# Will this change to a Trainium2 kernel pass its check?

The kernel runs 3 model parts in a row (ditl, mixerb, mamba370) on the 8 cores of one Trainium2 chip. It is written with Tile and Bass and kept as a source tree under src/, which a build step joins into one file. The check builds it, runs it in the instruction-level simulator with the race detector on, and compares the outputs with a reference. The source before the change passes.

## The change

~~~diff
--- a/src/ditl/finish.py
+++ b/src/ditl/finish.py
@@ -15,9 +15,9 @@
     v.tensor_tensor(g("x2")[:], f32(k, bank, 256), t.mrows[:, GATE2, :], ALU.mult).then_inc(k.DVE, 1)
     v.wait_ge(k.DVE, d0 + 1)
     v.scalar_tensor_tensor(g("y0")[:], g("x2")[:], 1.0, g("xb2")[:], ALU.mult, ALU.add, accum_out=g("yss")[:, 0:1]).then_inc(k.DVE, 1)
-    c.dve = c.y0 = d0 + 2
+    c.dve = c.y0[half] = d0 + 2
     c.bank[bank] = (k.DVE, d0 + 1)
 def send(k, c, half):
-    k.pool.wait_ge(k.DVE, c.y0)
+    k.pool.wait_ge(k.DVE, c.y0[half])
     exchange.spread_rows(k, c, getattr(k.t, f"y0f{half}")[:], getattr(k.t, f"y0{half}")[:], f"y0{half}")
 
--- a/src/mixerb/token_mix.py
+++ b/src/mixerb/token_mix.py
@@ -4,7 +4,7 @@
 from src.mixerb import config as cfg
 UP_AT = (1, 2, 3)
 PARTS = ((0, 512), (512, 256))
-def emit(k, c, b, x, x_arrival):
+def emit(k, c, b, x, x_arrival, x_first):
     t, p, p0, a0 = k.t, k.pe, c.pe, c.act
     wtu, wtd = getattr(t, f"wtu{b}"), getattr(t, f"wtd{b}")
     tile = lambda a, i: a[:].rearrange("p (q i) c -> p i q c", i=2)[:, i]
@@ -35,9 +35,13 @@
                 p.wait_ge(*c.bank[4 + 2 * i + (c0 > 0)])
                 p.matmul(acc(i, c0, n), lhsT=t.id[:], rhs=tile(x, i)[:, q:q + n // 256, :], start=True, stop=False)
     wait(k, p, cfg.l_tok(b))
-    residual()
+    if x_first:
+        residual()
     p.wait_ge(getattr(k.X, f"th{b}"), exchange.ARRIVED)
-    up(0), up(1), up(2), down(0), down(1), down(2)
+    up(0), up(1), up(2)
+    if not x_first:
+        residual()
+    down(0), down(1), down(2)
     k.act.wait_ge(k.DVE, c.vcolM)
     for j in range(3):
         k.act.wait_ge(k.PE, p0 + UP_AT[j])
--- a/src/schedule.py
+++ b/src/schedule.py
@@ -20,13 +20,13 @@
 ARRIVALS = ["first", "modA", "modB", "mix1a", "mix1b", "mix0a", "mix0b", "h21", "h20", "rs1a", "rs1b", "rs0a", "rs0b", "y01", "y00",
             "th0", "th1", "c0a", "c0b", "c1a", "c1b", "xn0", "xn1", "xT", "ba", "bb", "y2"]
 CREDITS = ["rows"]
-GATES = ["modA", "mix1b", "h21"]
+GATES = ["modA", "mix1b", "h21", "c0b"]
 def all_loads(k, pid):
     block0, block1 = mcfg.loads(k)
     return dcfg.loads(k, pid) + block0 + block1[:2] + bcfg.loads(k, pid) + block1[2:]
 def emit(k):
     c = start_counts(k)
-    c.wcu, c.turned1 = [0, 0], [0] * 4
+    c.wcu, c.y0, c.turned1 = [0, 0], [0, 0], [0] * 4
     t = k.t
     static = all_loads(k, 0)
     k.at = stream.table([len(b) for b in static])
@@ -47,7 +47,8 @@
     load(mcfg.FIRST, mcfg.l_down(0), "h21")
     x = mixer(k, c)
     k.sp.wait_ge(k.X.th0, ARRIVED)
-    stream.issue(k, k.sp, bundles, mcfg.l_down(0), len(bundles))
+    stream.issue(k, k.sp, bundles, mcfg.l_down(0), mcfg.l_down(1))
+    load(mcfg.l_down(1), len(bundles), "c0b")
     mamba(k, c, x)
     e = k.pool
     for n in ("first", "y01", "y00", "xn1", "y2"):
@@ -135,13 +136,13 @@
     oproj.project(k, c, 0, 0, 7, (2, 3))
     oproj.project(k, c, 0, 1, 7, (2, 3))
     finish.emit(k, c, 1, 1)
-    finish.send(k, c, 1)
 def mixer(k, c):
     t = k.t
     x, sums, full, arrival = t.y01[:96, :], t.yss1[:96, :], t.y0f1, k.X.y01
     for b in mcfg.BLOCKS:
         token_norm.emit(k, c, b, x, sums, 3)
         if b == 0:
+            finish.send(k, c, 1)
             mfold.bias(k, c, 0, 5)
             mfold.gain(k, c, 0)
             oproj.owner(k, c, 0, 6)
@@ -155,7 +156,7 @@
             bfold.vectors(k, c, 4)
             bfold.diagonals(k, c)
             bfold.weights(k, c)
-        token_mix.emit(k, c, b, full, arrival)
+        token_mix.emit(k, c, b, full, arrival, x_first=b == 1)
         if b == 1:
             exchange.await_credits(k, "rows")
         warm.spin(k, c, 7, 2)
~~~

## Review

The change splits the weight loads at a new gate c0b, delays finish.send and moves residual. What does src/schedule.py hold on the loads, gates and the order of emits on each engine?

~~~text
$ cat -n src/schedule.py | sed -n '1,80p'
1	from src.common import exchange, setup, stream, warm
2	from src.common.arena import end_of
3	from src.common.exchange import ARRIVED, LEFT
4	from src.common.kit import ALU, start_counts
5	from src.ditl import attention, config as dcfg, finish, mlp, modulation as mod, norm1, norm2, oproj, plan as dplan, qkv
6	from src.mamba370 import config as bcfg, conv, decay, fold as bfold, gate, link, mix, out as bout, plan as bplan, rms
7	from src.mixerb import channel_mlp, channel_norm, config as mcfg, fold as mfold, plan as mplan, token_mix, token_norm
8	RA = (0, dplan.MODULATION)
9	RL = (0, bplan.LATE)
10	RT = (6144, mplan.ROWS)
11	RO = (end_of(RA), dplan.OUT)
12	RF = (RO[0], bplan.FADES)
13	R0 = (end_of(RO), setup.REGION + dplan.WEIGHTS + dplan.SMALL)
14	R1 = (end_of(R0), dplan.EARLY)
15	RM = (end_of(R0), mplan.ACTS)
16	R2 = (max(end_of(R1), end_of(RM)), dplan.of_half(1) + dplan.of_half(0))
17	R3 = (end_of(R2), dplan.RESULT + mplan.WEIGHTS + bplan.WEIGHTS)
18	RB = (R2[0], bplan.ACTS)
19	REGIONS = [RA, RL, RT, RO, RF, R0, R1, RM, R2, R3, RB]
20	ARRIVALS = ["first", "modA", "modB", "mix1a", "mix1b", "mix0a", "mix0b", "h21", "h20", "rs1a", "rs1b", "rs0a", "rs0b", "y01", "y00",
21	            "th0", "th1", "c0a", "c0b", "c1a", "c1b", "xn0", "xn1", "xT", "ba", "bb", "y2"]
22	CREDITS = ["rows"]
23	GATES = ["modA", "mix1b", "h21"]
24	def all_loads(k, pid):
25	    block0, block1 = mcfg.loads(k)
26	    return dcfg.loads(k, pid) + block0 + block1[:2] + bcfg.loads(k, pid) + block1[2:]
27	def emit(k):
28	    c = start_counts(k)
29	    c.wcu, c.turned1 = [0, 0], [0] * 4
30	    t = k.t
31	    static = all_loads(k, 0)
32	    k.at = stream.table([len(b) for b in static])
33	    stream.issue(k, k.act, static, 0, dcfg.ON_ACT)
34	    stream.issue(k, k.sp, static, dcfg.ON_ACT, dcfg.L_WMA)
35	    pid = k.sp.partition_id()
36	    bundles = all_loads(k, pid)
37	    def load(first, last, behind):
38	        k.sp.wait_ge(getattr(k.L, behind), LEFT)
39	        stream.issue(k, k.sp, bundles, first, last)
40	    stream.issue(k, k.sp, bundles, dcfg.L_WMA, dcfg.L_WV)
41	    ditl_front(k, c)
42	    k.sp.wait_ge(k.DVE, c.ident)
43	    load(dcfg.L_WV, dcfg.L_WDN, "modA")
44	    load(dcfg.L_WDN, dcfg.END, "mix1b")
45	    ditl_back(k, c)
46	    k.sp.wait_ge(k.PE, c.mod_read)
47	    load(mcfg.FIRST, mcfg.l_down(0), "h21")
48	    x = mixer(k, c)
49	    k.sp.wait_ge(k.X.th0, ARRIVED)
50	    stream.issue(k, k.sp, bundles, mcfg.l_down(0), len(bundles))
51	    mamba(k, c, x)
52	    e = k.pool
53	    for n in ("first", "y01", "y00", "xn1", "y2"):
54	        e.wait_ge(getattr(k.X, n), ARRIVED)
55	    e.wait_ge(k.sent, c.sent)
56	    e.wait_ge(k.D.rows, LEFT)
57	    e.wait_ge(k.DVE, c.dve)
58	    e.wait_ge(k.ACT, c.act)
59	    e.wait_ge(k.PE, c.pe)
60	    e.nop().then_inc(k.end, 1)
61	    stored = {"y0f1": "y01", "y0f0": "y00", "y1f": "xn1", "y2f": "y2"}
62	    done = {(getattr(k.X, x), ARRIVED): [getattr(t, n)[:]] for n, x in stored.items()}
63	    done[(k.end, 1)] = [getattr(t, n)[:] for n in vars(t) if n not in stored] + [k.banks[:]]
64	    return done
65	def ditl_front(k, c):
66	    t = k.t
67	    setup.first(k, c)
68	    exchange.gather_slots(k, c, t.heard[:2], t.mhalf[:2], "first")
69	    setup.rest(k, c)
70	    mod.silu_cond(k, c)
71	    norm1.stats_on_act(k, c, 0)
72	    norm1.stats(k, c, 1)
73	    g = c.pool
74	    norm1.stats(k, c, 2)
75	    norm1.scale(k, c, 0, g - 1, k.act, ALU.add)
76	    norm1.scale(k, c, 1, g, k.act)
77	    norm1.stats(k, c, 3)
78	    mod.product(k, c, t.wmA, 2, dcfg.L_WMA, 4)
79	    at = c.pe
80	    mod.columns(k, c, dcfg.L_WMA, t.vrowA2[:], t.vcolA[:, 8:10], 5)
~~~

In the second half of src/schedule.py the change moves finish.send behind token_norm and passes x_first. In which order do the calls there stand around the moved lines?

~~~text
$ cat -n src/schedule.py | sed -n '81,160p'
81	    k.dve.wait_ge(k.DVE, c.dve)
82	    mod.send(k, c, t.mineA, t.mA, t.vcolA[:, dcfg.BMA:dcfg.BMA + 2], 4, at, "modA")
83	    warm.spin(k, c, 2, 7)
84	    norm1.scale(k, c, 2, g + 1, None)
85	    norm1.scale(k, c, 3, g + 2, k.act)
86	    norm1.copy_on_dve(k, c, 2)
87	    mod.columns(k, c, dcfg.L_VB, t.vrowB[:], t.vcolB[:, 0:22], 5)
88	    c.vcolB = c.dve
89	    warm.spin(k, c, 2, 7)
90	    norm1.modulate(k, c)
91	    qkv.keys_and_queries(k, c)
92	    qkv.values(k, c, (0,))
93	    attention.scores(k, c, 1)
94	    qkv.values(k, c, (1, 2, 3))
95	    attention.weigh(k, c, 1, second_modulation, qkv.copy_values)
96	    oproj.project(k, c, 1, 0, 5, (0, 1))
97	    oproj.project(k, c, 1, 1, 4, (2, 3))
98	def second_modulation(k, c):
99	    t = k.t
100	    mod.product(k, c, t.wmB, 4, dcfg.L_WMB, 0)
101	    c.mod_read = c.pe
102	    mod.columns(k, c, dcfg.L_WMB, t.vrowB2[:], t.vcolB[:, 22:26], 1)
103	    k.dve.wait_ge(k.DVE, c.dve)
104	    mod.send(k, c, t.mineB, t.mB, t.vcolB[:, dcfg.BMB:dcfg.BMB + 4], 0, c.mod_read, "modB")
105	def ditl_back(k, c):
106	    bfold.constants(k, c)
107	    oproj.own_rows(k, c, 1, 7)
108	    own = c.pe
109	    qkv.queries(k, c)
110	    mod.gathered(k, c)
111	    warm.spin(k, c, 2, 0)
112	    mod.along_rows(k, c, mod.GATE1, 1)
113	    c.rows1 = (k.ACT, c.act)
114	    oproj.prepare(k, c, 1, 7, own, c.rows1)
115	    oproj.owner(k, c, 1, 4)
116	    mod.along_rows(k, c, mod.SCALE2, 6)
117	    c.rows_norm = (k.ACT, c.act)
118	    norm2.statistics(k, c, 1, 2)
119	    norm2.emit(k, c, 1, 2, 5)
120	    attention.prepare(k, c, 0)
121	    oproj.own_rows(k, c, 0, 5)
122	    oproj.prepare(k, c, 0, 5, c.pe, c.rows1)
123	    mod.along_rows(k, c, mod.GATE2, 6)
124	    c.rows2 = (k.ACT, c.act)
125	    finish.prepare(k, c, 1)
126	    attention.transposes(k, c)
127	    warm.spin(k, c, 3, 5)
128	    mlp.up(k, c, 1, (2, 3))
129	    hid = c.hid
130	    attention.results(k, c, 0)
131	    mlp.down(k, c, 1, 0, hid, (0, 1))
132	    mlp.down(k, c, 1, 1, hid, (4, 5))
133	    mfold.columns(k, c, 6)
134	    mfold.token_rows(k, c, 0, 2)
135	    oproj.project(k, c, 0, 0, 7, (2, 3))
136	    oproj.project(k, c, 0, 1, 7, (2, 3))
137	    finish.emit(k, c, 1, 1)
138	    finish.send(k, c, 1)
139	def mixer(k, c):
140	    t = k.t
141	    x, sums, full, arrival = t.y01[:96, :], t.yss1[:96, :], t.y0f1, k.X.y01
142	    for b in mcfg.BLOCKS:
143	        token_norm.emit(k, c, b, x, sums, 3)
144	        if b == 0:
145	            mfold.bias(k, c, 0, 5)
146	            mfold.gain(k, c, 0)
147	            oproj.owner(k, c, 0, 6)
148	            norm2.statistics(k, c, 0, 2)
149	            norm2.emit(k, c, 0, 2, 7)
150	            finish.prepare(k, c, 0)
151	        else:
152	            mlp.down(k, c, 0, 0, c.hid0, (2, 3))
153	            mfold.bias(k, c, 1, 5)
154	            mfold.gain(k, c, 1)
155	            bfold.vectors(k, c, 4)
156	            bfold.diagonals(k, c)
157	            bfold.weights(k, c)
158	        token_mix.emit(k, c, b, full, arrival)
159	        if b == 1:
160	            exchange.await_credits(k, "rows")
~~~

The change moves residual in src/mixerb/token_mix.py behind the up products for block 0. Which banks, semaphores and counts does the unchanged file set for residual, up and down?

~~~text
$ cat -n src/mixerb/token_mix.py | sed -n '1,80p'
1	from src.common import exchange
2	from src.common.kit import ACT, wide
3	from src.common.stream import wait
4	from src.mixerb import config as cfg
5	UP_AT = (1, 2, 3)
6	PARTS = ((0, 512), (512, 256))
7	def emit(k, c, b, x, x_arrival):
8	    t, p, p0, a0 = k.t, k.pe, c.pe, c.act
9	    wtu, wtd = getattr(t, f"wtu{b}"), getattr(t, f"wtd{b}")
10	    tile = lambda a, i: a[:].rearrange("p (q i) c -> p i q c", i=2)[:, i]
11	    acc = lambda i, c0, n: wide(k, 4 + 2 * i, 768)[:, c0:c0 + n]
12	    def up(j):
13	        if j < 2:
14	            p.wait_ge(*c.bank[2 * j])
15	            p.wait_ge(*c.bank[2 * j + 1])
16	        else:
17	            p.wait_ge(k.ACT, a0 + 1)
18	        for i in range(2):
19	            for c0, n in PARTS:
20	                q = c0 // 256
21	                mm = p.matmul(wide(k, 2 * (j % 2), 768)[:, c0:c0 + n], lhsT=wtu[:, i, j * 128:j * 128 + 128], rhs=tile(t.hA, i)[:, q:q + n // 256, :], start=i == 0, stop=i == 1)
22	        mm.then_inc(k.PE, 1)
23	    def down(j):
24	        p.wait_ge(k.ACT, a0 + 1 + j)
25	        for i in range(2):
26	            for c0, n in PARTS:
27	                mm = p.matmul(acc(i, c0, n), lhsT=wtd[:, j, i * 128:i * 128 + 128], rhs=t.tg[:, j, c0:c0 + n], start=False, stop=j == 2)
28	            if j == 2 or i == 1:
29	                mm.then_inc(k.PE, 1)
30	    def residual():
31	        p.wait_ge(x_arrival, exchange.ARRIVED)
32	        for i in range(2):
33	            for c0, n in PARTS:
34	                q = c0 // 256
35	                p.wait_ge(*c.bank[4 + 2 * i + (c0 > 0)])
36	                p.matmul(acc(i, c0, n), lhsT=t.id[:], rhs=tile(x, i)[:, q:q + n // 256, :], start=True, stop=False)
37	    wait(k, p, cfg.l_tok(b))
38	    residual()
39	    p.wait_ge(getattr(k.X, f"th{b}"), exchange.ARRIVED)
40	    up(0), up(1), up(2), down(0), down(1), down(2)
41	    k.act.wait_ge(k.DVE, c.vcolM)
42	    for j in range(3):
43	        k.act.wait_ge(k.PE, p0 + UP_AT[j])
44	        col = cfg.PER_BLOCK * b + cfg.BTU + j
45	        k.act.activation(t.tg[:, j, :], wide(k, 2 * (j % 2), 768), ACT.Gelu_apprx_tanh, bias=t.vcolM[:, col:col + 1]).then_inc(k.ACT, 1)
46	    c.pe, c.act = p0 + 7, a0 + 3
47	    c.acc = p0 + 6
48	    c.bank[0] = c.bank[1] = (k.ACT, a0 + 3)
49	    c.bank[2] = c.bank[3] = (k.ACT, a0 + 2)
~~~

Lines 7 to 49 of src/mixerb/token_mix.py show waits on c.bank, ACT counts, x_arrival and th{b} and no increment in residual. How do the semaphores in k.L and spread_rows work in src/common/exchange.py?

~~~text
$ cat -n src/common/exchange.py | sed -n '1,80p'
1	ARRIVED = LEFT = 16
2	CREDITS = 16
3	ROWS = "R (S a) c -> S (R a) c"
4	SPREAD = "R (m a) c -> S (R a) m c"
5	SLOTS = "R p m -> S p R m"
6	def send(k, c, out, src, name, **pattern):
7	    local = getattr(k.L, name, None)
8	    c.sent += 16 * (local is None)
9	    k.pool.remote_dma_broadcast_einops(out, src, remote_sem=getattr(k.X, name), local_sem=local or k.sent, **pattern)
10	def scatter_tile(k, c, out, src, name):
11	    send(k, c, out, src, name, rearrange=ROWS)
12	def spread_rows(k, c, out, src, name):
13	    send(k, c, out, src, name, repeat=SPREAD, sizes={"a": 16})
14	def gather_slots(k, c, out, src, name):
15	    send(k, c, out, src, name, repeat=SLOTS)
16	def credit(k, name):
17	    k.pool.remote_sem_update_broadcast(getattr(k.C, name), getattr(k.D, name))
18	def await_credits(k, name):
19	    k.pool.wait_ge(getattr(k.C, name), CREDITS)
~~~

Lines 139 to 160 of src/schedule.py show the mixer loop over mcfg.BLOCKS. Which bundles lie from l_down(0) to l_down(1) and behind, and which tiles do they fill, in src/mixerb/config.py?

~~~text
$ cat -n src/mixerb/config.py | sed -n '1,80p'
1	from src.ditl import config as before
2	from src.ditl.config import chunks, rows
3	EPS = 1e-6
4	BLOCKS = (0, 1)
5	BTU, BTD, GC, BC, BUP, PER_BLOCK = 0, 3, 5, 11, 17, 20
6	FIRST = before.END
7	L_VEC = FIRST + 2
8	SECOND = FIRST + 4
9	END = SECOND + 6
10	def l_tok(b):
11	    return (FIRST, SECOND)[b]
12	def l_up(b):
13	    return (FIRST + 1, SECOND + 1)[b]
14	def l_down(b):
15	    return (FIRST + 3, SECOND + 5)[b]
16	def loads(k):
17	    t = k.t
18	    vec, out = [], []
19	    for b in BLOCKS:
20	        g = lambda n: k.ins[f"mixerb_{n}{b}"]
21	        r = PER_BLOCK * b
22	        for at, n, src in ((BTU, 3, g("b_tu")), (BTD, 2, g("b_td")), (GC, 6, g("g_c")), (BC, 6, g("b_c")), (BUP, 3, k.ins[f"mixerb_b_c{b}up"])):
23	            vec.append((t.vrowM[r + at:r + at + n, :], rows(src)))
24	        row = lambda src: src.rearrange("(o c) -> o c", o=1)
25	        vec += [(t.trow[:, 2 * b, :], row(g("g_t"))), (t.trow[:, 2 * b + 1, :], row(g("b_t")))]
26	        vec.append((getattr(t, f"bcd{b}")[:], k.ins[f"mixerb_b_c{b}down"].rearrange("(o c) -> o c", o=1)))
27	        out += [
28	            [(getattr(t, f"wtu{b}")[:], chunks(g("w_tu"))), (getattr(t, f"wtd{b}")[:], chunks(g("w_td")))],
29	            [(getattr(t, f"wcu{b}")[:], chunks(k.ins[f"mixerb_w_c{b}up"]))],
30	            [(getattr(t, f"wcd{b}")[:], chunks(k.ins[f"mixerb_w_c{b}down"]))],
31	        ]
32	    return out[:2] + [vec] + out[2:3], out[3:]
~~~

Where do the channel exchange c0b and the readers of the late weights stand in mixer and mamba?

~~~text
$ cat -n src/schedule.py | sed -n '159,238p'
159	        if b == 1:
160	            exchange.await_credits(k, "rows")
161	        warm.spin(k, c, 7, 2)
162	        channel_norm.emit(k, c, b)
163	        warm.spin(k, c, 2, 2)
164	        channel_mlp.emit(k, c, b)
165	        if b == 0:
166	            mlp.up(k, c, 0, (4, 5))
167	            c.hid0 = c.hid
168	            mfold.token_rows(k, c, 1, 2)
169	        else:
170	            mlp.down(k, c, 0, 1, c.hid0, (4, 5))
171	        channel_mlp.owner(k, c, b, 3)
172	        if b == 0:
173	            k.pool.wait_ge(k.PE, c.pe)
174	            exchange.credit(k, "rows")
175	        x, sums = getattr(t, f"xn{b}")[:], getattr(t, f"xss{b}")[:]
176	        full, arrival = (t.xA, t.y1f)[b], getattr(k.X, f"xn{b}")
177	        if b == 0:
178	            channel_mlp.send(k, c, b, full)
179	    return x
180	def mamba(k, c, x):
181	    t = k.t
182	    c.projected, c.kept, c.tapped, c.tanh, c.gated, c.gz, c.spread, c.faded = ({} for _ in range(8))
183	    put, get, (v0, v1) = bcfg.PUT, bcfg.GET, bcfg.VAL
184	    rms.emit(k, c, x, t.xss1[:, 1:2], 3, 4)
185	    channel_mlp.send(k, c, 1, t.y1f)
186	    bout.residual(k, c, x)
187	    bfold.rates(k, c)
188	    finish.emit(k, c, 0, 6)
189	    finish.send(k, c, 0)
190	    warm.spin(k, c, 8, 1)
191	    decay.columns(k, c)
192	    conv.project(k, c, put)
193	    decay.rows(k, c)
194	    conv.project(k, c, get)
195	    conv.project(k, c, v0)
196	    conv.keep_on_act(k, c, put)
197	    decay.exponential(k, c)
198	    conv.keep_on_act(k, c, get)
199	    decay.softplus(k, c)
200	    conv.taps(k, c, put)
201	    conv.taps(k, c, get)
202	    conv.project(k, c, v1)
203	    gate.project(k, c, 0)
204	    decay.running(k, c)
205	    decay.spread(k, c, 5)
206	    decay.negative(k, c)
207	    conv.keep_on_dve(k, c, v0)
208	    conv.keep_on_dve(k, c, v1)
209	    conv.tanh(k, c, 0, conv.BANK[put], c.tapped[put])
210	    conv.tanh(k, c, 1, conv.BANK[get], c.tapped[get])
211	    conv.silu(k, c, t.sT[:, put, :], 0, conv.BANK[put])
212	    conv.silu(k, c, t.sT[:, get, :], 1, conv.BANK[get])
213	    ready = c.dve
214	    gate.tanh(k, c, 0)
215	    gate.silu(k, c, 0)
216	    decay.fades(k, c, 0, 5)
217	    decay.spread(k, c, 6)
218	    conv.taps(k, c, v0)
219	    conv.taps(k, c, v1)
220	    decay.fades(k, c, 0, 6)
221	    link.product(k, c, 1, ready)
222	    link.quarter(k, c, 1)
223	    decay.mask_second(k, c, 5)
224	    conv.tanh(k, c, 2, conv.BANK[v0], c.tapped[v0])
225	    conv.tanh(k, c, 3, conv.BANK[v1], c.tapped[v1])
226	    conv.silu(k, c, t.sT[:, v0, :], 2, conv.BANK[v0])
227	    conv.silu(k, c, t.sT[:, v1, :], 3, conv.BANK[v1])
228	    ready = c.dve
229	    gate.project(k, c, 1)
230	    decay.fades(k, c, 1, 5)
231	    decay.mask_second(k, c, 6)
232	    link.transposes(k, c, 2, ready)
233	    decay.fades(k, c, 1, 6)
234	    link.link(k, c, 0)
235	    link.values(k, c, 2)
236	    gate.tanh(k, c, 1)
237	    link.link(k, c, 1)
238	    gate.silu(k, c, 1)
~~~

Index SECOND+5 is the last bundle, wcd1. The hazards are the order of cpart reads by the c0b send at the end, and the wait on wcd1. Where does src/mixerb/channel_mlp.py wait on l_down(1) and touch cpart?

~~~text
$ cat -n src/mixerb/channel_mlp.py | sed -n '1,70p'
1	from src.common import exchange
2	from src.common.kit import ACT, ALU, f32, wide
3	from src.common.ownersum import emit as ownersum_emit
4	from src.common.stream import wait
5	from src.mixerb import channel_norm, config as cfg
6	PARTS = ((0, 512), (512, 256))
7	FIRST = (6, 0)
8	UP_AT, DOWN_AT = ((1, 2, 3), (7, 8, 9)), (5, 10)
9	GELU_AT, ROWS_AT = ((1, 2, 3), (6, 7, 8)), (5, 9)
10	def emit(k, c, b):
11	    t, p, p0, a0, d0 = k.t, k.pe, c.pe, c.act, c.dve
12	    wcu, wcd, bias = getattr(t, f"wcu{b}"), getattr(t, f"wcd{b}"), getattr(t, f"bupf{b}")
13	    def up(i, m):
14	        w = 3 * i + m
15	        p.wait_ge(*(c.bank[4 + w] if w < 2 else (k.ACT, a0 + GELU_AT[(w - 2) // 3][(w - 2) % 3])))
16	        for kk in range(6):
17	            mm = p.matmul(f32(k, 4 + w % 2, 128), lhsT=wcu[:, kk, m * 128:m * 128 + 128], rhs=t.chT[:, kk, i, :], start=kk == 0, stop=kk == 5)
18	        mm.then_inc(k.PE, 1)
19	    def down(i):
20	        for m in range(3):
21	            p.wait_ge(k.ACT, a0 + GELU_AT[i][m])
22	            for n, (c0, w) in enumerate(PARTS):
23	                if m == 0:
24	                    p.wait_ge(*c.bank[FIRST[i] + n])
25	                mm = p.matmul(wide(k, FIRST[i], 768)[:, c0:c0 + w], lhsT=t.chid[:, i, m, :], rhs=wcd[:, m, c0:c0 + w], start=m == 0, stop=m == 2)
26	                if m == 2:
27	                    mm.then_inc(k.PE, 1)
28	    def gelus(i):
29	        for m in range(3):
30	            k.act.wait_ge(k.PE, p0 + UP_AT[i][m])
31	            k.act.activation(t.chid[:, i, m, :], f32(k, 4 + (3 * i + m) % 2, 128), ACT.Gelu_apprx_tanh, bias=bias[:, m:m + 1]).then_inc(k.ACT, 1)
32	    def leave(i):
33	        k.act.wait_ge(k.PE, p0 + DOWN_AT[i])
34	        k.act.copy(t.cpart[:, i, 0:512], f32(k, FIRST[i])).then_inc(k.ACT, 1)
35	        k.dve.wait_ge(k.PE, p0 + DOWN_AT[i] + 1)
36	        k.dve.tensor_copy(t.cpart[:, i, 512:768], f32(k, FIRST[i] + 1, 256)).then_inc(k.DVE, 1)
37	        k.pool.wait_ge(k.ACT, a0 + ROWS_AT[i])
38	        k.pool.wait_ge(k.DVE, d0 + 2 + i)
39	        exchange.scatter_tile(k, c, t.crecv[:, i, :], t.cpart[:, i, :], f"c{b}{'ab'[i]}")
40	        c.bank[FIRST[i]], c.bank[FIRST[i] + 1] = (k.ACT, a0 + ROWS_AT[i]), (k.DVE, d0 + 2 + i)
41	    wait(k, p, cfg.l_down(b))
42	    p.wait_ge(k.DVE, c.wcu[b])
43	    for i in range(2):
44	        p.wait_ge(k.ACT, c.chT[i][0])
45	        p.wait_ge(k.DVE, c.chT[i][1])
46	        for m in range(3):
47	            up(i, m)
48	        gelus(i)
49	        if i == 0:
50	            c.pe = p0 + 3
51	            channel_norm.second(k, c, a0 + 4, d0 + 1)
52	            c.bank[0], c.bank[1] = (k.ACT, c.chT[0][0]), (k.DVE, c.chT[0][1])
53	            c.bank[2], c.bank[3] = (k.ACT, a0 + 4), (k.DVE, d0 + 1)
54	        down(i)
55	        leave(i)
56	    c.pe, c.act, c.dve = p0 + 11, a0 + 9, d0 + 3
57	    c.bank[4], c.bank[5] = (k.ACT, a0 + 7), (k.ACT, a0 + 8)
58	def owner(k, c, b, bank):
59	    k.pe.wait_ge(k.ACT, c.x1b + 1)
60	    from_tiles = [getattr(k.X, f"c{b}{s}") for s in "ab"]
61	    ownersum_emit(k, c, k.t.crecv, from_tiles, exchange.ARRIVED, 3, bank, bias=getattr(k.t, f"bcd{b}"), own=k.t.x1b)
62	    k.dve.wait_ge(k.PE, c.pe)
63	    k.dve.tensor_scalar(getattr(k.t, f"xn{b}")[:], f32(k, bank, 256, 96), 1.0, None, ALU.mult, ALU.add, accum_out=getattr(k.t, f"xss{b}")[:, 0:1]).then_inc(k.DVE, 1)
64	    c.dve = c.xn = c.dve + 1
65	    c.bank[bank] = (k.DVE, c.dve)
66	def send(k, c, b, out):
67	    k.pool.wait_ge(k.DVE, c.xn)
68	    exchange.spread_rows(k, c, out[:], getattr(k.t, f"xn{b}")[:], f"xn{b}")
~~~

Line 143 of src/schedule.py runs token_norm.emit, now ahead of the y01 send. The hazards are PSUM banks 0 to 3, no longer covered by the waits of residual, and the Pool order, th0 before y01. What does src/mixerb/token_norm.py do on each engine?

~~~text
$ cat -n src/mixerb/token_norm.py | sed -n '1,60p'
1	from src.common import exchange, ownernorm
2	def emit(k, c, b, x, sums, bank):
3	    t = k.t
4	    g = lambda n: getattr(t, n + str(b))
5	    ownernorm.squares(k, c, x, sums, t.tsq[:])
6	    ownernorm.stats(k, c, sums, g("tvar")[:], g("trs")[:], t.blk3[:96].rearrange("p q b -> p (q b)"), bank)
7	    k.dve.wait_ge(k.ACT, c.tgb)
8	    ownernorm.scaled(k, c, x, g("trs")[:], t.tgb[:, 2 * b, :], t.tgb[:, 2 * b + 1, :], t.tmid[:], t.th[:], bank)
9	    k.pool.wait_ge(k.DVE, c.dve)
10	    exchange.spread_rows(k, c, t.hA[:], t.th[:], f"th{b}")
~~~

Lines 13 to 19 of src/mixerb/token_mix.py show up waiting on c.bank 0 to 3, so a stale entry is a hazard. Which engine and count does src/ditl/finish.py record for the banks in emit?

~~~text
$ cat -n src/ditl/finish.py | sed -n '1,24p'
1	from src.common import exchange, ownersum
2	from src.common.kit import ALU, f32
3	from src.ditl.modulation import GATE2, GATE2_BIAS
4	def prepare(k, c, half):
5	    t, v = k.t, k.dve
6	    v.wait_ge(k.DVE, c.dve)
7	    v.wait_ge(*c.rows2)
8	    v.tensor_tensor(getattr(t, f"xb2{half}")[:], getattr(t, f"x1{half}")[:], t.mrows[:, GATE2_BIAS, :], ALU.add).then_inc(k.DVE, 1)
9	    c.dve = c.xb2 = c.dve + 1
10	def emit(k, c, half, bank):
11	    t, v, d0 = k.t, k.dve, c.dve
12	    g = lambda n: getattr(t, n + str(half))
13	    ownersum.emit(k, c, g("recv"), [getattr(k.X, f"rs{half}{s}") for s in "ab"], exchange.ARRIVED, 4, bank)
14	    v.wait_ge(k.PE, c.pe)
15	    v.tensor_tensor(g("x2")[:], f32(k, bank, 256), t.mrows[:, GATE2, :], ALU.mult).then_inc(k.DVE, 1)
16	    v.wait_ge(k.DVE, d0 + 1)
17	    v.scalar_tensor_tensor(g("y0")[:], g("x2")[:], 1.0, g("xb2")[:], ALU.mult, ALU.add, accum_out=g("yss")[:, 0:1]).then_inc(k.DVE, 1)
18	    c.dve = c.y0 = d0 + 2
19	    c.bank[bank] = (k.DVE, d0 + 1)
20	def send(k, c, half):
21	    k.pool.wait_ge(k.DVE, c.y0)
22	    exchange.spread_rows(k, c, getattr(k.t, f"y0f{half}")[:], getattr(k.t, f"y0{half}")[:], f"y0{half}")
~~~

Lines 147 to 149 of src/schedule.py run oproj.owner on bank 6 and norm2 on banks 2 and 7 before token_mix. Does src/ditl/norm2.py record bank 2 and bank 7 with the last reader, so that up and residual wait for it?

~~~text
$ cat -n src/ditl/norm2.py | sed -n '1,60p'
1	from src.common import exchange, ownernorm
2	from src.common.kit import bf16
3	from src.ditl.modulation import SCALE2, SHIFT2
4	def statistics(k, c, half, bs):
5	    g = lambda n: getattr(k.t, n + str(half))
6	    ownernorm.stats(k, c, g("nss")[:], g("nvar")[:], g("nrs")[:], k.t.blk4[:].rearrange("p q b -> p (q b)"), bs)
7	def emit(k, c, half, bs, bt):
8	    t, p = k.t, k.pe
9	    g = lambda n: getattr(t, n + str(half))
10	    k.dve.wait_ge(*c.rows_norm)
11	    ownernorm.scaled(k, c, g("x1")[:], g("nrs")[:], t.mrows[:, SCALE2, :], t.mrows[:, SHIFT2, :], g("h2c")[:], g("h2n")[:], bs)
12	    p.wait_ge(k.DVE, c.dve)
13	    p.wait_ge(*c.bank[bt])
14	    for f in range(2):
15	        mm = p.transpose(bf16(k, bt)[:, f * 128:f * 128 + 128], g("h2n")[:, f * 128:f * 128 + 128], t.id[:])
16	    mm.then_inc(k.PE, 1)
17	    c.pe += 1
18	    k.act.wait_ge(k.PE, c.pe)
19	    k.act.copy(g("h2T")[:].rearrange("p (q f) s -> p f q s", f=2), bf16(k, bt, 256).rearrange("p (f q s) -> p f q s", f=2, q=4)).then_inc(k.ACT, 1)
20	    c.act += 1
21	    c.bank[bt] = (k.ACT, c.act)
22	    k.pool.wait_ge(k.ACT, c.act)
23	    exchange.gather_slots(k, c, g("h2")[:], g("h2T")[:].rearrange("p j s -> p (j s)"), f"h2{half}")
~~~

Lines 131 and 132 of src/schedule.py run mlp.down for half 1 on banks 0, 1, 4 and 5. Which engine releases these banks in src/ditl/mlp.py, and is each one recorded in c.bank?

~~~text
$ cat -n src/ditl/mlp.py | sed -n '1,60p'
1	from src.common import exchange
2	from src.common.kit import ACT, f32
3	from src.common.stream import wait
4	from src.ditl import config as cfg
5	def up(k, c, half, banks):
6	    t, p, p0, a0 = k.t, k.pe, c.pe, c.act
7	    h2, hid = getattr(t, f"h2{half}"), getattr(t, f"hid{half}")
8	    wait(k, p, cfg.L_WUP)
9	    p.wait_ge(getattr(k.X, f"h2{half}"), exchange.ARRIVED)
10	    for m in range(4):
11	        b = banks[m % 2]
12	        p.wait_ge(*(c.bank[b] if m < 2 else (k.ACT, a0 + m - 1)))
13	        for j in range(8):
14	            mm = p.matmul(f32(k, b, 256), lhsT=t.wup[:, j, m * 128:m * 128 + 128], rhs=h2[:, :, j * 32:j * 32 + 32], start=j == 0, stop=j == 7)
15	        mm.then_inc(k.PE, 1)
16	        k.act.wait_ge(k.PE, p0 + 1 + m)
17	        k.act.activation(hid[:, m].rearrange("p i (r a) -> p r i a", a=16), f32(k, b, 256).rearrange("p (r i a) -> p r i a", r=8, i=2),
18	                         ACT.Gelu_apprx_tanh, bias=t.vcolB[:, cfg.BUP + m:cfg.BUP + m + 1]).then_inc(k.ACT, 1)
19	    c.pe, c.act = p0 + 4, a0 + 4
20	    c.hid = a0 + 1
21	    c.bank[banks[0]], c.bank[banks[1]] = (k.ACT, a0 + 3), (k.ACT, a0 + 4)
22	def down(k, c, half, i, hid, banks):
23	    t, p, p0 = k.t, k.pe, c.pe
24	    g = lambda n: getattr(t, n + str(half))
25	    wait(k, p, cfg.L_WDN)
26	    for b in banks:
27	        p.wait_ge(*c.bank[b])
28	    for m in range(4):
29	        p.wait_ge(k.ACT, hid + m)
30	        for n, b in enumerate(banks):
31	            mm = p.matmul(f32(k, b), lhsT=g("hid")[:, m, i, :], rhs=t.wdn[:, m, n * 512:n * 512 + 512], start=m == 0, stop=m == 3)
32	            if m == 3:
33	                mm.then_inc(k.PE, 1)
34	    k.act.wait_ge(k.PE, p0 + 1)
35	    k.act.copy(g("part")[:, i, 0:512], f32(k, banks[0])).then_inc(k.ACT, 1)
36	    k.dve.wait_ge(k.PE, p0 + 2)
37	    k.dve.tensor_copy(g("part")[:, i, 512:1024], f32(k, banks[1])).then_inc(k.DVE, 1)
38	    c.pe, c.act, c.dve = p0 + 2, c.act + 1, c.dve + 1
39	    c.bank[banks[0]], c.bank[banks[1]] = (k.ACT, c.act), (k.DVE, c.dve)
40	    k.pool.wait_ge(k.ACT, c.act)
41	    k.pool.wait_ge(k.DVE, c.dve)
42	    exchange.scatter_tile(k, c, g("recv")[:, i, :], g("part")[:, i, :], f"rs{half}{'ab'[i]}")
~~~

src/mixerb/token_norm.py lines 5 to 8 work bank 3 through ownernorm, and src/ditl/norm2.py lines 6 and 11 work bank 2. Does src/common/ownernorm.py record the last reader of these banks in c.bank before up(1) overwrites them?

~~~text
$ cat -n src/common/ownernorm.py | sed -n '1,50p'
1	from src.common.kit import ACT, ALU, f32
2	def squares(k, c, x, sums, scratch):
3	    k.act.wait_ge(k.DVE, c.dve)
4	    k.act.activation(scratch, x, ACT.Square, accum_out=sums[:, 1:2]).then_inc(k.ACT, 1)
5	    k.pool.wait_ge(k.DVE, c.dve)
6	    k.pool.tensor_scalar(sums[:, 2:3], sums[:, 0:1], -1.0, None, ALU.mult).then_inc(k.POOL, 1)
7	    c.act, c.pool = c.act + 1, c.pool + 1
8	    c.squared = (c.act, c.pool)
9	def stats(k, c, sums, var, rs, fold, bank):
10	    n, p = sums.shape[0], k.pe
11	    ps = f32(k, bank, 3, n)
12	    p.wait_ge(*c.bank[bank])
13	    p.matmul(ps, lhsT=k.t.epsr[:, 0:n], rhs=k.t.epsr[:, 128:131], start=True, stop=False)
14	    p.wait_ge(k.ACT, c.squared[0])
15	    p.wait_ge(k.POOL, c.squared[1])
16	    p.matmul(ps, lhsT=fold, rhs=sums, start=False, stop=True).then_inc(k.PE, 1)
17	    k.dve.wait_ge(k.PE, c.pe + 1)
18	    k.dve.tensor_scalar(var, ps[:, 2:3], ps[:, 0:1], ps[:, 1:2], ALU.mult, ALU.add).then_inc(k.DVE, 1)
19	    k.pool.wait_ge(k.DVE, c.dve + 1)
20	    k.pool.tensor_tensor(rs, var, k.t.mhalf[:n, 0:1], ALU.pow).then_inc(k.POOL, 1)
21	    c.dve, c.pe, c.pool = c.dve + 1, c.pe + 1, c.pool + 1
22	    c.rs[bank] = c.pool
23	def scaled(k, c, x, rs, gain, shift, mid, out, bank):
24	    v, d0, n = k.dve, c.dve, x.shape[0]
25	    v.scalar_tensor_tensor(mid, x, f32(k, bank, 1, n), gain, ALU.subtract, ALU.mult).then_inc(k.DVE, 1)
26	    v.wait_ge(k.DVE, d0 + 1)
27	    v.wait_ge(k.POOL, c.rs[bank])
28	    v.scalar_tensor_tensor(out, mid, rs, shift, ALU.mult, ALU.add).then_inc(k.DVE, 1)
29	    c.dve = d0 + 2
30	    c.bank[bank] = (k.DVE, d0 + 1)
~~~

Does the run of the changed kernel pass?

## Verdict

1. The change sends y01 behind th0 on Pool, moves block 0's residual behind its up products, and loads wcd1 behind c0b.
2. PSUM: up still waits for banks 0 to 3; mlp.py line 39, finish.py line 19 and ownernorm.py line 30 record their readers. Residual keeps its waits on banks 4 to 7 and precedes down, so start=True comes first. It increments nothing, so UP_AT and c.acc hold.
3. Pool: token_norm.py line 9 waits for DVE work emitted after y0, and neither send waits for residual. No cycle appears.
4. Gate: exchange.py line 7 gives c0b its own semaphore, and line 8 leaves it out of c.sent, which schedule.py line 55 waits for. c0b needs l_down(0), not l_down(1); wcd1 is the last bundle, index SECOND+5, so the wait holds back no other bundle.
5. End: channel_mlp.py line 41 makes PE wait for wcd1, hence for c0b's departure, before block 1 rewrites cpart and before k.end.
6. The heaviest risk, lost cover for early up, comes out closed.

Forecast: passes.

## The check

~~~text
tile_stack_ditl_mixerb_mamba370.py: 37 modules, 1747 lines
Relative error of output 0 in the simulator: 2.356e-03
Relative error of output 1 in the simulator: 5.168e-03
Relative error of output 2 in the simulator: 6.841e-03
1 passed
~~~

## What the pass rests on

The run passed with relative errors of 2.356e-03, 5.168e-03 and 6.841e-03. With y01 now sent behind th0 on Pool, block 0's residual relies on its arrival wait in src/mixerb/token_mix.py. Does the kernel fail when that wait is kept for block 1 and taken from block 0?

The wait on x_arrival in residual guards block 0's read of y0f1, which the other cores fill by the y01 send. That send now stands behind th0 on Pool, so the th0 arrival that PE waits for does not show that y01 has landed. Without the wait, the identity matmuls of residual in block 0 read y0f1 with nothing that orders them behind the remote writes, and the race detector should name a race on y0f1. Block 1 keeps its wait.

~~~diff
--- a/src/mixerb/token_mix.py
+++ b/src/mixerb/token_mix.py
@@ -28,7 +28,8 @@
             if j == 2 or i == 1:
                 mm.then_inc(k.PE, 1)
     def residual():
-        p.wait_ge(x_arrival, exchange.ARRIVED)
+        if x_first:
+            p.wait_ge(x_arrival, exchange.ARRIVED)
         for i in range(2):
             for c0, n in PARTS:
                 q = c0 // 256
~~~

The build likely succeeds and the simulated run stops with a RaceCondition on y0f1, between block 0's residual matmul on PE and the remote writes of y01.

~~~text
tile_stack_ditl_mixerb_mamba370.py: 37 modules, 1748 lines
E   concourse.bass_interp.WorkerRaceCondition: Worker process crashed during simulation: 1 (exit code 1), 2 (exit code 1), 3 (exit code 1), 4 (exit code 1), 5 (exit code 1), 6 (exit code 1), 7 (exit code 1), 8 (exit code 1)
E   Worker 1 raised bass_rust.RaceCondition: Multi-core race on timed_kernel/y0f1_217: prior op issued by core 4, current op issued by core 0 (detected on core 0)
E   READ(timed_kernel/y0f1_217) without proper synchronization with prior op WRITE(timed_kernel/y0f1_217) that updates x_y01 to 2, but this READ only waited on x_y01 >= 0.
E   Prior Instruction I-1264 :  PL RemoteDMABroadcastHostgenTriggerAnt wait:S[count_dve]>=102 out=[dt.bfloat16@timed_kernel/y0f1_217_set:[[2048, 128], [1, 2048]]] in=[dt.bfloat16@timed_kernel/y01_193_set:[[256, 128], [1, 256]]] contiguous_bytes=512 remote_sem=118 remote_sem_name=x_y01 local_sem_update=SyncUpdate(sync_type='semaphore', id=152, ant_name='sent', update_mode='sem-add-imm', update_value=16, update_reg=None) src_stride_d=0 src_stride_i=4194304 src_stride_j=262144 dst_stride_s=4194304 dst_stride_i=512 dst_stride_j=262144 dim_i=8 dim_j=16 dst_shared=False cce=0 cce_dtype=0 replica_group_size=8 port_peer_only=False  layer=timed_kernel
E   Current Instruction I-1359 :  PE Matmult wait:S[count_act]>=32 out=[dt.float32@banks_set+2048:[[4096, 128], [1, 512]]] in=[dt.bfloat16@timed_kernel/y0f1_217_set:[[2048, 128], [512, 2], [1, 256]], dt.bfloat16@timed_kernel/id_109_set:[[128, 128], [1, 128]]] start_tensor_calc=True stop_tensor_calc=False tile_size=(128, 128) tile_position=(0, 0)  layer=timed_kernel
E   Prior WRITE AP: PhysicalAccessPattern(ap=[[2048, 16], [256, 8], [1, 256]], offset=131072, dtype=dt.bfloat16, dynamic_ap_info=None, memref='timed_kernel/y0f1_217', memsetref='timed_kernel/y0f1_217_set', shape_register=None, bass_ap=None)
E   Current READ AP: PhysicalAccessPattern(ap=[[2048, 128], [512, 2], [1, 256]], offset=0, dtype=dt.bfloat16, dynamic_ap_info=None, memref='timed_kernel/y0f1_217', memsetref='timed_kernel/y0f1_217_set', shape_register=None, bass_ap=None)
E   Shadow view of prior WRITE:962
E   Shadow view of current READ:1113
E   Prior Instruction Traceback:
E     File "test_sim_stack_ditl_mixerb_mamba370.py", line 1161, in test_tile_stack_ditl_mixerb_mamba370
E       _rtest()
E     File "test_sim_stack_ditl_mixerb_mamba370.py", line 867, in test_tile_stack_ditl_mixerb_mamba370
E       _ret = tile_stack_ditl_mixerb_mamba370_kernel(tc, ins, outs)
E     File "src/main.py:28, in tile_stack_ditl_mixerb_mamba370_kernel
E       done.update(schedule__emit(k))
E     File "src/schedule.py:48, in schedule__emit
E       x = schedule__mixer(k, c)
E     File "src/schedule.py:145, in schedule__mixer
E       ditl_finish__send(k, c, 1)
E     File "src/ditl/finish.py:22, in ditl_finish__send
E       common_exchange__spread_rows(k, c, getattr(k.t, f"y0f{half}")[:], getattr(k.t, f"y0{half}")[:], f"y0{half}")
E     File "src/common/exchange.py:13, in common_exchange__spread_rows
E       common_exchange__send(k, c, out, src, name, repeat=common_exchange__SPREAD, sizes={"a": 16})
E     File "src/common/exchange.py:9, in common_exchange__send
E       k.pool.remote_dma_broadcast_einops(out, src, remote_sem=getattr(k.X, name), local_sem=local or k.sent, **pattern)
E     File "concourse/bass.py", line 830, in remote_dma_broadcast_einops
E   Current Instruction Traceback:
E     File "test_sim_stack_ditl_mixerb_mamba370.py", line 1161, in test_tile_stack_ditl_mixerb_mamba370
E       _rtest()
E     File "test_sim_stack_ditl_mixerb_mamba370.py", line 867, in test_tile_stack_ditl_mixerb_mamba370
E       _ret = tile_stack_ditl_mixerb_mamba370_kernel(tc, ins, outs)
E     File "src/main.py:28, in tile_stack_ditl_mixerb_mamba370_kernel
E       done.update(schedule__emit(k))
E     File "src/schedule.py:48, in schedule__emit
E       x = schedule__mixer(k, c)
E     File "src/schedule.py:159, in schedule__mixer
E       mixerb_token_mix__emit(k, c, b, full, arrival, x_first=b == 1)
E     File "src/mixerb/token_mix.py:44, in mixerb_token_mix__emit
...
E     File "src/mixerb/token_mix.py:37, in residual
E       p.matmul(acc(i, c0, n), lhsT=t.id[:], rhs=tile(x, i)[:, q:q + n // 256, :], start=True, stop=False)
E   caused by RuntimeError: in instruction I-1359: OpDebugInfo(OpDebugInfoData { op_name: None, tensorizer_id: None, filename: Some("tile_stack_ditl_mixerb_mamba370.py"), lineno: Some(1439), bass_funcname: Some("mixerb_token_mix__emit.<locals>.residual"), kernel_name: Some("test_tile_stack_ditl_mixerb_mamba370:timed_kernel"), 
E   (The other workers' errors are in this exception's `raised`, and on stderr.)
1 failed
~~~

## Why

In the changed src/mixerb/token_mix.py, block 0's residual runs behind up(2) and ahead of down(0). It still waits on PE for x_y01 before its matmuls read y0f1, and for banks 4 to 7. Residual increments nothing, so the PE counts that follow keep their values. The changed kernel passed. Taking the x_y01 wait from block 0 alone, with the th0 wait left in place, ended in a RaceCondition: the matmul's read of y0f1 had waited only for x_y01 >= 0, against core 4's remote write. That run isolates this wait; no run isolates the c0b gate, the indexed c.y0 or the moved send.

Block 0's read of y0f1 held with the x_y01 wait ahead of it, with residual before or after up, and failed, after up, when the th0 wait stood without it.

Read before the verdict: src/schedule.py:1-80, src/schedule.py:81-160, src/mixerb/token_mix.py:1-80, src/common/exchange.py:1-80, src/mixerb/config.py:1-80, src/schedule.py:159-238, src/mixerb/channel_mlp.py:1-70, src/mixerb/token_norm.py:1-60, src/ditl/finish.py:1-24, src/ditl/norm2.py:1-60, src/ditl/mlp.py:1-60, src/common/ownernorm.py:1-50.
